# Will this change to a Trainium2 kernel pass its check?

The kernel runs 3 model parts in a row (gemma1b, dsv2, olmo1) on the 8 cores of one Trainium2 chip. It is written with Tile and Bass and kept as a source tree under src/, which a build step joins into one file. The check builds it, runs it in the instruction-level simulator with the race detector on, and compares the outputs with a reference. The source before the change passes.

## The change

~~~diff
--- a/src/gemma1b/turn_x.py
+++ b/src/gemma1b/turn_x.py
@@ -16,13 +16,16 @@
     e = ts(k.dve, out, src, gain, ALU.mult) if kt in SHARE else activate(k, out, src, ACT.Copy, scale=gain)
     k.banks.free[b] = e
     k.m.setdefault("xT", []).append(e)
+def _rest(n):
+    return range(4 * n, min(4 * n + 4, KT))
 def turn_rest(k, n, bank):
-    tiles_ = range(4 * n, min(4 * n + 4, KT))
     k.pe.wait(k.m["x"][2], k.banks.free[bank])
-    for kt in tiles_:
-        t = turn(k, k.banks.turn(bank, 128, 128, 128 * (kt - 4 * n)), k.sb["x_tok"][:, 2, bass.ds(kt, 128, step=KT)], k.c["ident"], mark=kt == tiles_[-1])
-    k.act.wait(t, k.m["g_a"])
-    for kt in tiles_:
+    for kt in _rest(n):
+        k.m["rest", n] = turn(k, k.banks.turn(bank, 128, 128, 128 * (kt - 4 * n)), k.sb["x_tok"][:, 2, bass.ds(kt, 128, step=KT)],
+                              k.c["ident"], mark=kt == _rest(n)[-1])
+def evict_rest(k, n, bank):
+    k.act.wait(k.m["rest", n], k.m["g_a"])
+    for kt in _rest(n):
         src, gain = k.banks.turn(bank, 128, 128, 128 * (kt - 4 * n)), k.g["g_a"][:, kt : kt + 1]
         e = activate(k, k.sb["xT"][:, kt, 256:384], src, ACT.Copy, scale=gain)
     k.banks.free[bank] = e
--- a/src/phases/attention.py
+++ b/src/phases/attention.py
@@ -13,9 +13,9 @@
     inputs.load_tables(k)
     act_tables.use(k, "exp")
     consts.fill(k)
+    inputs.load_own(k)
     inputs.pad(k)
     consts.load_gains(k)
-    inputs.load_own(k)
     consts.load_rotation(k)
     d_inputs.load_small(k)
     consts.load_tables(k)
@@ -27,9 +27,8 @@
     for k0 in (0, 3, 6):
         inputs.load_up(k, "w_gate", 0, k0, k0 + 3)
     inputs.load_x48(k)
-    for k0 in (0, 3, 6):
+    for k0 in (0, 3):
         inputs.load_up(k, "w_up", 0, k0, k0 + 3)
-    inputs.load_up(k, "w_gate", 1, 0, 9)
 def turn_and_project_keys(k):
     warm(k, 8, 5)
     consts.first_gain(k)
@@ -59,35 +58,43 @@
     qkv.project(k, "q", 0)
     qkv.scales(k, "q", 0)
     tables.build_queries(k, 1, 0)
+    turn_x.token_scales(k, 0, 2)
+    warm(k, 2, 6)
     qkv.turn_rotated(k, "k", 0, 0)
+    warm(k, 2, 6)
+    qkv.rotate(k, "q", 0, 0)
     qkv.turn_rotated(k, "k", 1, 1)
-    qkv.rotate(k, "q", 0, 0)
+    qkv.project(k, "v", 0)
+    qkv.values(k, 0)
     turn_x.token_squares(k, 2)
-    turn_x.token_scales(k, 0, 3)
+    qkv.turn_rotated(k, "q", 0, 0)
     turn_x.turn_rest(k, 0, 6)
-    qkv.project(k, "v", 0)
-    qkv.turn_rotated(k, "q", 0, 0)
-    qkv.values(k, 0)
     turn_x.turn_rest(k, 1, 4)
     attend.scores(k, 0, 2)
     attend.softmax(k, 0, 2)
     qkv.project(k, "v", 1)
-    turn_x.turn_rest(k, 2, 6)
     qkv.values(k, 1)
+    turn_x.evict_rest(k, 0, 6)
+    turn_x.evict_rest(k, 1, 4)
+    warm(k, 4, 1)
+    attend.turn_probs(k, 0, 5)
+    turn_x.turn_rest(k, 2, 3)
+    turn_x.evict_rest(k, 2, 3)
+    warm(k, 2, 1)
+    attend.mix(k, 0, 7)
     turn_x.token_ew(k, 2, 3)
-    qkv.project(k, "k", 2)
-    attend.turn_probs(k, 0, 5)
-    qkv.scales(k, "k", 2)
-    attend.mix(k, 0, 7)
-    qkv.project(k, "q", 1)
     out.partial(k, 0, ((0, 0, 3, False), (2, 3, 2, True), (3, 5, 2, False), (5, 7, 2, True)))
 def second_queries(k):
+    qkv.project(k, "k", 2)
+    qkv.scales(k, "k", 2)
+    turn_x.own_ew(k, 1, 7)
     qkv.rotate(k, "k", 2, 1)
-    turn_x.own_ew(k, 1, 7)
+    qkv.project(k, "q", 1)
     tables.build_queries(k, 1, 1)
     qkv.scales(k, "q", 1)
     qkv.rotate(k, "q", 1, 0)
     qkv.project(k, "v", 2)
+    turn_x.token_scales(k, 2, 3)
     qkv.turn_rotated(k, "k", 2, 1)
     qkv.values(k, 2)
     consts.turn_gains(k, 5)
@@ -108,8 +115,9 @@
     first_loads(k)
     turn_and_project_keys(k)
     first_queries(k)
-    inputs.load_up(k, "w_up", 1, 0, 9, k.m["w parts", 0].ready)
-    d_inputs.load_kv(k)
+    inputs.load_up(k, "w_up", 0, 6, 9, k.m["w parts", 0].ready)
+    for name in ("w_gate", "w_up"):
+        inputs.load_up(k, name, 1, 0, 9)
     second_queries(k)
     residual(k)
     act_tables.use(k, "gelu")
--- a/src/phases/mlp.py
+++ b/src/phases/mlp.py
@@ -4,7 +4,8 @@
 from src.gemma1b import attend, finish, inputs, mlp, out
 UP = ((0, 2), (1, 3))
 def stream_for_dsv2(k):
-    inputs.load_down(k, 0, 3, k.m["hT", 1].ready)
+    d_inputs.load_kv(k, k.m["hT", 0])
+    inputs.load_down(k, 0, 3)
     inputs.load_down(k, 3, 7)
     d_inputs.load_tiles(k, "w_q", 0, 16, [k.m["head scale", "q", 1], k.m["xo"]])
     d_inputs.load_tiles(k, "w_lift", 0, 4)
@@ -28,7 +29,7 @@
         up(g, j)
         for step in last_group(k, n):
             step()
-        for i in {2: (0,), 3: (1,), 4: (2, 3), 5: (4, 5), 6: (6,), 7: (7,), 8: (8,)}.get(n, ()):
+        for i in {7: (0, 1), 8: (2, 3), 9: (4,), 10: (5, 6), 11: (7,), 12: (8,)}.get(n, ()):
             fold.fold_tile(k, "wkv", i)
     act_tables.use(k, "exp")
     d_inputs.pad(k, [k.m["x1", 2], k.m["y_attn", 1]])
~~~

## Review

The diff splits turn_rest into a turn and an eviction, moves loads and reorders first_queries. No source line is printed yet beyond the diff. Which files does src/ hold?

~~~text
$ wc -l src/*
    1 src/NAME
  206 src/build.py
    3 src/common/act_tables.py
   37 src/common/arena.py
   10 src/common/banks.py
   85 src/common/consts.py
   28 src/common/exchange.py
   16 src/common/finished.py
   34 src/common/kit.py
   29 src/common/lanes.py
   38 src/common/norms.py
   28 src/common/ops.py
   23 src/common/softmax.py
   16 src/common/stream.py
    7 src/common/warm.py
   32 src/dsv2/attend.py
    9 src/dsv2/config.py
   42 src/dsv2/fold.py
   33 src/dsv2/inputs.py
   37 src/dsv2/lift.py
   66 src/dsv2/mlp.py
   51 src/dsv2/out.py
   29 src/dsv2/plan.py
   53 src/dsv2/project.py
   11 src/dsv2/rows.py
   40 src/gemma1b/attend.py
   10 src/gemma1b/config.py
   39 src/gemma1b/finish.py
   65 src/gemma1b/inputs.py
   61 src/gemma1b/mlp.py
   99 src/gemma1b/out.py
   28 src/gemma1b/plan.py
   64 src/gemma1b/qkv.py
   20 src/gemma1b/tables.py
   70 src/gemma1b/turn_x.py
   31 src/main.py
   57 src/olmo1/attend.py
    3 src/olmo1/config.py
   14 src/olmo1/inputs.py
   14 src/olmo1/keys.py
   19 src/olmo1/out.py
   16 src/olmo1/plan.py
   47 src/olmo1/project.py
  115 src/phases/attention.py
   83 src/phases/dsv2.py
    4 src/phases/keys.py
   88 src/phases/last.py
   62 src/phases/mlp.py
   13 src/schedule.py
 1986 total
~~~

The listing shows src/ with 1986 lines, among them src/phases/attention.py with 115 lines. What is the order of first_loads and first_queries before the change?

~~~text
$ cat -n src/phases/attention.py | sed -n '1,80p'
1	from src.common import act_tables, consts
2	from src.common.warm import warm
3	from src.dsv2 import inputs as d_inputs
4	from src.gemma1b import attend, inputs, out, qkv, tables, turn_x
5	def first_loads(k):
6	    k.read_core_index()
7	    consts.load_ident(k)
8	    inputs.load_x(k, 0)
9	    consts.load_gain(k)
10	    inputs.load_x(k, 1)
11	    inputs.load_head_gains(k)
12	    inputs.load_keys(k)
13	    inputs.load_tables(k)
14	    act_tables.use(k, "exp")
15	    consts.fill(k)
16	    inputs.pad(k)
17	    consts.load_gains(k)
18	    inputs.load_own(k)
19	    consts.load_rotation(k)
20	    d_inputs.load_small(k)
21	    consts.load_tables(k)
22	    k.exchange.prime()
23	    inputs.load_qkv(k, "w_q", k.m["x"][1])
24	    inputs.load_qkv(k, "w_v")
25	    inputs.load_last_x(k)
26	    inputs.load_out(k)
27	    for k0 in (0, 3, 6):
28	        inputs.load_up(k, "w_gate", 0, k0, k0 + 3)
29	    inputs.load_x48(k)
30	    for k0 in (0, 3, 6):
31	        inputs.load_up(k, "w_up", 0, k0, k0 + 3)
32	    inputs.load_up(k, "w_gate", 1, 0, 9)
33	def turn_and_project_keys(k):
34	    warm(k, 8, 5)
35	    consts.first_gain(k)
36	    turn_x.pick(k)
37	    turn_x.token_squares(k, 0)
38	    for kt in range(9):
39	        turn_x.turn_tile(k, kt)
40	        if kt > 2:
41	            qkv.keys(k, kt - 3)
42	        if kt == 2:
43	            turn_x.token_squares(k, 1)
44	            warm(k, 4, 5)
45	        if kt == 4:
46	            tables.spread_gains(k, 1)
47	        if kt > 4:
48	            tables.build_keys(k, 1, kt - 5)
49	    for kt in range(6, 9):
50	        qkv.keys(k, kt)
51	def first_queries(k):
52	    turn_x.token_ew(k, 0, 2)
53	    turn_x.own_ew(k, 0, 7)
54	    warm(k, 4, 5)
55	    qkv.scales(k, "k", 0)
56	    qkv.rotate(k, "k", 0, 0)
57	    qkv.scales(k, "k", 1)
58	    qkv.rotate(k, "k", 1, 1)
59	    qkv.project(k, "q", 0)
60	    qkv.scales(k, "q", 0)
61	    tables.build_queries(k, 1, 0)
62	    qkv.turn_rotated(k, "k", 0, 0)
63	    qkv.turn_rotated(k, "k", 1, 1)
64	    qkv.rotate(k, "q", 0, 0)
65	    turn_x.token_squares(k, 2)
66	    turn_x.token_scales(k, 0, 3)
67	    turn_x.turn_rest(k, 0, 6)
68	    qkv.project(k, "v", 0)
69	    qkv.turn_rotated(k, "q", 0, 0)
70	    qkv.values(k, 0)
71	    turn_x.turn_rest(k, 1, 4)
72	    attend.scores(k, 0, 2)
73	    attend.softmax(k, 0, 2)
74	    qkv.project(k, "v", 1)
75	    turn_x.turn_rest(k, 2, 6)
76	    qkv.values(k, 1)
77	    turn_x.token_ew(k, 2, 3)
78	    qkv.project(k, "k", 2)
79	    attend.turn_probs(k, 0, 5)
80	    qkv.scales(k, "k", 2)
~~~

Lines 51 to 80 show first_queries before the change, with token_scales(k, 0, 3) at line 66 and turn_rest on banks 6, 4 and 6; lines after 80 were not shown. Which engines, waits and banks do the functions of src/gemma1b/turn_x.py use?

~~~text
$ cat -n src/gemma1b/turn_x.py | sed -n '1,70p'
1	import concourse.bass as bass
2	from src.common.kit import ACT, ALU, F32
3	from src.common.ops import activate, copy, mm, rsqrt, ts, turn
4	from src.gemma1b.config import EPS, KT, OWN
5	SHARE = (0, 2, 4, 6, 8)
6	TURN = (0, 7, 6)
7	def turn_tile(k, kt):
8	    b = TURN[kt % 3]
9	    k.pe.wait(k.m["ident"], k.banks.free[b])
10	    for i in range(2):
11	        k.pe.wait(k.m["x"][i])
12	        t = turn(k, k.banks.turn(b, 128, 128, 128 * i), k.sb["x_tok"][:, i, bass.ds(kt, 128, step=KT)], k.c["ident"], mark=i == 1)
13	    out, src, gain = k.sb["xT"][:, kt, 0:256], k.banks.turn(b, 128, 256), k.g["g_a"][:, kt : kt + 1]
14	    lane = k.dve if kt in SHARE else k.act
15	    lane.wait(t, k.m["g_a"])
16	    e = ts(k.dve, out, src, gain, ALU.mult) if kt in SHARE else activate(k, out, src, ACT.Copy, scale=gain)
17	    k.banks.free[b] = e
18	    k.m.setdefault("xT", []).append(e)
19	def turn_rest(k, n, bank):
20	    tiles_ = range(4 * n, min(4 * n + 4, KT))
21	    k.pe.wait(k.m["x"][2], k.banks.free[bank])
22	    for kt in tiles_:
23	        t = turn(k, k.banks.turn(bank, 128, 128, 128 * (kt - 4 * n)), k.sb["x_tok"][:, 2, bass.ds(kt, 128, step=KT)], k.c["ident"], mark=kt == tiles_[-1])
24	    k.act.wait(t, k.m["g_a"])
25	    for kt in tiles_:
26	        src, gain = k.banks.turn(bank, 128, 128, 128 * (kt - 4 * n)), k.g["g_a"][:, kt : kt + 1]
27	        e = activate(k, k.sb["xT"][:, kt, 256:384], src, ACT.Copy, scale=gain)
28	    k.banks.free[bank] = e
29	    k.m.setdefault("xT rest", []).append(e)
30	def pick(k):
31	    k.m["pick"] = copy(k.dve, k.sb.tiny("pick", [128, 64], F32)[:], k.c["ident"][:, bass.ds(k.dve_pid % 2, 64, step=2)])
32	def token_squares(k, i):
33	    sb = k.sb
34	    if i == 0:
35	        sb.tiny("x_ssq", [128, 3], F32)
36	    k.act.wait(k.m["x"][i])
37	    k.m["x_ssq", i] = activate(k, sb["junk"][:, i, :], sb["x_tok"][:, i, :], ACT.Square, accum=sb["x_ssq"][:, i : i + 1])
38	def token_ew(k, i0, i1):
39	    sb, c = k.sb, slice(i0, i1)
40	    if i0 == 0:
41	        for n in ("x_w", "x_r", "x_ew"):
42	            sb.tiny(n, [128, 3], F32)
43	    k.dve.wait([k.m["x_ssq", i] for i in range(i0, i1)])
44	    a = ts(k.dve, sb["x_w"][:, c], sb["x_ssq"][:, c], 1.0 / 1152, ALU.mult, EPS, ALU.add)
45	    k.dve.wait(a)
46	    b = ts(k.dve, sb["x_ew"][:, c], sb["x_w"][:, c], EPS, ALU.mult)
47	    for i in range(i0, i1):
48	        k.m["ew", i] = b
49	def token_scales(k, i0, i1):
50	    sb, r = k.sb, k.sb["x_r"][:, i0:i1]
51	    k.act.wait([k.m["x_ssq", i] for i in range(i0, i1)], k.m["eps"])
52	    e = rsqrt(k, r, r, sb["x_ssq"][:, i0:i1], 1.0 / 1152, sb["eps"][:])
53	    for i in range(i0, i1):
54	        k.m["r", i] = e
55	def own_ew(k, i, bank):
56	    sb, n = k.sb, 64 * (2 - i)
57	    if i == 0:
58	        sb.tiny("q_ew", [128, 2], F32)
59	    out = k.banks.acc(bank, n, 1)
60	    for part, j in enumerate((0, 1) if i == 0 else (2,)):
61	        k.pe.wait(k.m["ew", j], k.m["pick"], k.banks.free[bank])
62	        t = mm(k, out[64 * part : 64 * part + 64, :], sb["pick"][:], sb["x_ew"][:, j : j + 1], True, True, mark=True)
63	    k.dve.wait(t)
64	    k.m["q ew", i] = k.banks.free[bank] = copy(k.dve, sb["q_ew"][0:n, i : i + 1], out)
65	def own_x(k, bank):
66	    k.pe.wait(k.m["x48"], k.banks.free[bank])
67	    for kt in range(KT):
68	        t = turn(k, k.banks.turn(bank, 128, OWN, OWN * kt), k.sb["x48"][:, 128 * kt : 128 * kt + 128], k.c["ident"][0:48, 0:48], mark=kt == KT - 1)
69	    k.dve.wait(t)
70	    k.m["xo"] = k.banks.free[bank] = copy(k.dve, k.sb["xo"][:], k.banks.turn(bank, 128, 432).rearrange("p (k t) -> p k t", k=KT))
~~~

Lines 51 to 80 of src/phases/attention.py left the tail of the file unseen, and that tail holds second_queries. What follows line 80?

~~~text
$ cat -n src/phases/attention.py | sed -n '81,115p'
81	    attend.mix(k, 0, 7)
82	    qkv.project(k, "q", 1)
83	    out.partial(k, 0, ((0, 0, 3, False), (2, 3, 2, True), (3, 5, 2, False), (5, 7, 2, True)))
84	def second_queries(k):
85	    qkv.rotate(k, "k", 2, 1)
86	    turn_x.own_ew(k, 1, 7)
87	    tables.build_queries(k, 1, 1)
88	    qkv.scales(k, "q", 1)
89	    qkv.rotate(k, "q", 1, 0)
90	    qkv.project(k, "v", 2)
91	    qkv.turn_rotated(k, "k", 2, 1)
92	    qkv.values(k, 2)
93	    consts.turn_gains(k, 5)
94	    turn_x.own_x(k, 2)
95	def residual(k):
96	    out.over_heads(k, 0, 0)
97	    out.first_norm(k, 0, 3)
98	    out.second_start(k, 0)
99	    qkv.turn_rotated(k, "q", 1, 0)
100	    out.second_squares(k, 0)
101	    out.second_start(k, 1)
102	    out.second_end(k, 0, 7)
103	    out.second_squares(k, 1)
104	    attend.scores(k, 1, 3)
105	    out.second_end(k, 1, 5)
106	    attend.softmax(k, 1, 3)
107	def gemma1b_attention(k):
108	    first_loads(k)
109	    turn_and_project_keys(k)
110	    first_queries(k)
111	    inputs.load_up(k, "w_up", 1, 0, 9, k.m["w parts", 0].ready)
112	    d_inputs.load_kv(k)
113	    second_queries(k)
114	    residual(k)
115	    act_tables.use(k, "gelu")
~~~

turn_x.py line 28 sets free[bank] only after the evictions. The hazard opened is that banks 6, 4 and 3 may be overwritten between turn and eviction. Which banks do the functions of qkv.py write, and what do they wait on?

~~~text
$ cat -n src/gemma1b/qkv.py | sed -n '1,64p'
1	import concourse.bass as bass
2	from src.common.kit import ACT, ALU, F32
3	from src.common.ops import activate, copy, mm, rsqrt, stt, tt, turn
4	from src.gemma1b.config import KT
5	BANK = {("k", 0): 2, ("k", 1): 3, ("k", 2): 4, ("q", 0): 5, ("q", 1): 6, ("v", 0): 7, ("v", 1): 0, ("v", 2): 1}
6	def _mm(k, what, i, kt):
7	    w, n = k.sb[f"w_{what}"][:, kt, :], _rows(what, i)
8	    if what == "q":
9	        x = k.sb["xT"][:, kt, bass.ds(k.pe_parity + 256 * i, n, step=2)]
10	    else:
11	        x = k.sb["xT"][:, kt, 128 * i : 128 * i + 128]
12	    return mm(k, k.banks.acc(BANK[what, i], n, 256), x, w, kt == 0, kt == KT - 1, mark=kt == KT - 1)
13	def keys(k, kt):
14	    k.pe.wait(k.m["xT"][kt], k.m["w_k"], [k.banks.free[BANK["k", i]] for i in range(2)])
15	    for i in range(2):
16	        k.m["proj", "k", i] = _mm(k, "k", i, kt)
17	def project(k, what, i):
18	    late = i == 2 or (what, i) == ("q", 1)
19	    k.pe.wait(k.m["xT rest" if late else "xT"], k.m[f"w_{what}"], k.banks.free[BANK[what, i]])
20	    for kt in range(KT):
21	        k.m["proj", what, i] = _mm(k, what, i, kt)
22	def values(k, i):
23	    bank = BANK["v", i]
24	    k.act.wait(k.m["proj", "v", i], k.m["r", i])
25	    e = activate(k, k.sb["v"][:, i, :], k.banks.acc(bank, 128, 256), ACT.Copy, scale=k.sb["x_r"][:, i : i + 1])
26	    k.banks.free[bank] = e
27	    k.m.setdefault("v", []).append(e)
28	def _rows(what, i):
29	    return 64 if (what, i) == ("q", 1) else 128
30	def _scale(k, what, i):
31	    n, at = _rows(what, i), i + 3 * (what == "q")
32	    return k.sb["h_ssq"][0:n, at : at + 1], k.sb["h_rr"][0:n, at : at + 1]
33	def scales(k, what, i):
34	    sb, n = k.sb, _rows(what, i)
35	    if "h_ssq" not in sb.tensors:
36	        sb.tiny("h_ssq", [128, 5], F32), sb.tiny("h_rr", [128, 5], F32)
37	    src, (ssq, rr) = k.banks.acc(BANK[what, i], n, 256), _scale(k, what, i)
38	    k.act.wait(k.m["proj", what, i], k.m.get("junk"))
39	    a = k.m["junk"] = activate(k, sb["junk"][0:n, 0, 0:256], src, ACT.Square, accum=ssq)
40	    ew, ew_ready = (sb["x_ew"], k.m["ew", i]) if what == "k" else (sb["q_ew"], k.m["q ew", i])
41	    k.act.wait(a, ew_ready)
42	    k.m["head scale", what, i] = rsqrt(k, rr, rr, ssq, 1.0 / 256, ew[0:n, i : i + 1])
43	def rotate(k, what, i, slot):
44	    sb, dve, pool, n = k.sb, k.dve, k.pool, _rows(what, i)
45	    src, (_, rr) = k.banks.acc(BANK[what, i], n, 256), _scale(k, what, i)
46	    dve.wait(k.m["head scale", what, i], k.m["table", what] if what == "k" else k.m["table", what, i], k.m.get(("t free", slot)))
47	    c, s = "c" + what, "s" + what
48	    t1, t2, kr = sb["t1"][0:n, slot, :], sb["t2"][0:n, slot, :], sb["kr"][0:n, slot, :]
49	    stt(dve, t1, src, rr, sb[c][0:n, i, :], ALU.mult, ALU.mult)
50	    a = stt(dve, t2, src, rr, sb[s][0:n, i, :], ALU.mult, ALU.mult)
51	    k.banks.free[BANK[what, i]] = a
52	    pool.wait(a, k.m.get(("kr free", slot)))
53	    tt(pool, kr[:, 0:128], t1[:, 0:128], t2[:, 128:256], ALU.subtract)
54	    k.m["t free", slot] = k.m["kr", what, i] = tt(pool, kr[:, 128:256], t1[:, 128:256], t2[:, 0:128], ALU.add)
55	def turn_rotated(k, what, i, slot):
56	    sb, n, bank = k.sb, _rows(what, i), BANK[what, i]
57	    k.pe.wait(k.m["kr", what, i], k.banks.free[bank])
58	    for half in (0, 1):
59	        t = turn(k, k.banks.turn(bank, 128, n, n * half), sb["kr"][0:n, slot, 128 * half : 128 * half + 128], k.c["ident"][0:n, 0:n], mark=half == 1)
60	    k.m["kr free", slot] = t
61	    k.dve.wait(t)
62	    e = copy(k.dve, sb[f"{what}T"][:, :, 128 * i : 128 * i + n], k.banks.turn(bank, 128, 2 * n).rearrange("p (h t) -> p h t", h=2))
63	    k.banks.free[bank] = e
64	    k.m.setdefault(f"{what}T", []).append(e)
~~~

The files show banks by number. What stands in the small common file warm.py?

~~~text
$ grep -rnE . src/common/warm.py
1:from src.common.ops import mm
2:def warm(k, n, bank):
3:    k.pe.wait(k.m["ones"], k.banks.free[bank])
4:    ones = k.sb["ones"][:]
5:    for _ in range(n):
6:        t = mm(k, k.banks.acc(bank, 128, 512), ones, ones.unsqueeze(1).to_broadcast([128, 4, 128]), True, True, mark=_ == n - 1)
7:    k.banks.free[bank] = t
~~~

The qkv.py lines gave banks for projections; scores uses bank 2 and mix bank 7 by argument. Which banks does src/gemma1b/attend.py use in scores, softmax, turn_probs and mix, and with which waits?

~~~text
$ cat -n src/gemma1b/attend.py | sed -n '1,40p'
1	from src.common.ops import act_copy, copy, mm, turn
2	from src.common.softmax import row_softmax
3	from src.gemma1b.config import SCALE
4	ROWS = (128, 64)
5	BLOCKS = (2, 3)
6	def scores(k, a, bank):
7	    sb, n, keys = k.sb, ROWS[a], 128 * BLOCKS[a]
8	    k.pe.wait(k.m["kT"][0 : BLOCKS[a]], k.m["qT"][a], k.m["own"], k.banks.free[bank])
9	    s = k.banks.acc(bank, n, keys)
10	    mm(k, s, k.c["ident"][0:n, 0:n], sb["mask"][0:n, a, 0:keys], True, False)
11	    for half in (0, 1):
12	        t = mm(k, s, sb["qT"][:, half, 128 * a : 128 * a + n], sb["kT"][:, half, 0:keys], False, half == 1, mark=half == 1)
13	    k.m["scores", a] = (s, t, sb["prob"][0:n, a, 0:keys], sb["probn"][0:n, a, 0:keys])
14	def softmax(k, a, bank):
15	    (k.m["prob", a],), (k.banks.free[bank],) = row_softmax(k, f"g{a}", [k.m["scores", a]], SCALE)
16	def turn_probs(k, a, bank):
17	    sb, n, blocks = k.sb, ROWS[a], BLOCKS[a]
18	    k.pe.wait(k.m["prob", a], k.banks.free[bank])
19	    for i in range(blocks):
20	        t = turn(k, k.banks.turn(bank, 128, n, n * i), sb["probn"][0:n, a, 128 * i : 128 * i + 128], k.c["ident"][0:n, 0:n], mark=i == blocks - 1)
21	    out, src = sb["probT"][:, 0:blocks, 128 * a : 128 * a + n], k.banks.turn(bank, 128, blocks * n).rearrange("p (i t) -> p i t", i=blocks)
22	    lane = (k.dve, k.act)[a]
23	    lane.wait(t)
24	    k.m["probT", a] = k.banks.free[bank] = copy(lane, out, src) if a == 0 else act_copy(k, out, src)
25	def mix(k, a, bank):
26	    sb, n, blocks = k.sb, ROWS[a], BLOCKS[a]
27	    k.pe.wait(k.m["probT", a], k.m["v"][0:blocks], k.banks.free[bank])
28	    for half in (0, 1):
29	        for i in range(blocks):
30	            t = mm(k, k.banks.acc(bank, 128, n, n * half), sb["v"][:, i, 128 * half : 128 * half + 128],
31	                   sb["probT"][:, i, 128 * a : 128 * a + n], i == 0, i == blocks - 1, mark=i == blocks - 1)
32	    out = sb["mixT"][:, :, 128 * a : 128 * a + n]
33	    if a:
34	        k.act.wait(t)
35	        k.m["mixT", a] = k.banks.free[bank] = act_copy(k, out, k.banks.acc(bank, 128, 2 * n).rearrange("p (h t) -> p h t", h=2))
36	    else:
37	        k.dve.wait(t)
38	        for half in (0, 1):
39	            src = k.banks.acc(bank, 128, n, n * half).rearrange("p (g s t) -> p g s t", g=2, s=8)
40	            k.m["mixT", a] = k.banks.free[bank] = copy(k.dve, out[:, half].rearrange("p (s g t) -> p g s t", s=8, g=2), src)
~~~

Which banks and waits do the spread_gains, build_keys and build_queries of src/gemma1b/tables.py use, and do they touch bank 1, which warm now writes?

~~~text
$ cat -n src/gemma1b/tables.py | sed -n '1,20p'
1	from src.common.kit import ALU
2	from src.common.ops import mm, tt
3	def spread_gains(k, bank):
4	    k.pe.wait(k.m["g_n"], k.m["ones"], k.banks.free[bank])
5	    k.m["head gains"] = mm(k, k.banks.acc(bank, 128, 512), k.sb["ones"][0:1, :], k.sb["head_gains"][0:1, :], True, True, mark=True)
6	def _build(k, bank, first, names, sources, rows, tiles, parts):
7	    gains = k.banks.acc(bank, 128, 256, first)
8	    for part in parts:
9	        i, half = divmod(part, 2)
10	        out, x = k.sb[names[i]][rows, tiles, 128 * half : 128 * half + 128], k.sb[sources[i]][rows, tiles, :]
11	        g = gains[rows, 128 * half : 128 * half + 128].unsqueeze(1).to_broadcast(list(x.shape))
12	        e = tt(k.dve, out, x, g, ALU.mult)
13	    k.banks.free[bank] = e
14	    return e
15	def build_keys(k, bank, part):
16	    k.dve.wait(k.m["head gains"], k.m["cos"])
17	    k.m["table", "k"] = _build(k, bank, 0, ("ck", "sk"), ("cos", "sin"), slice(0, 128), slice(0, 3), [part])
18	def build_queries(k, bank, i):
19	    k.dve.wait(k.m["head gains"], k.m["own"])
20	    k.m["table", "q", i] = _build(k, bank, 256, ("cq", "sq"), ("cos_q", "sin_q"), slice(0, (128, 64)[i]), slice(i, i + 1), range(4))
~~~

tables.py shows spread_gains filling 512 columns of its bank, and build_queries reading columns from 256 after waits on head gains and own; warm(k, 4, 1) and warm(k, 2, 1) fill 512 columns of bank 1. How does banks.py carve a bank?

~~~text
$ grep -rnE . src/common/banks.py
1:from concourse import mybir
2:class Banks:
3:    def __init__(self, nc):
4:        self.f32 = [nc.alloc_psum_tensor(f"bank{b}", [128, 512], mybir.dt.float32) for b in range(8)]
5:        self.bf16 = [t.bitcast(mybir.dt.bfloat16) for t in self.f32]
6:        self.free = [None] * 8
7:    def acc(self, b, n, cols, first=0):
8:        return self.f32[b][0:n, first : first + cols]
9:    def turn(self, b, n, cols, first=0):
10:        return self.bf16[b][0:n, first : first + cols]
~~~

tables.py showed build_queries waiting on head gains, which spread_gains sets with one matmul. Is that matmul issued again in any place of src/ before build_queries for tile 1, and who reads the cq and sq tables?

~~~text
$ grep -rnE 'spread_gains|head gains|build_queries|build_keys|head_gains|"c" \+ what|"table", what|warm\(' src
src/gemma1b/inputs.py:51:def load_head_gains(k):
src/gemma1b/inputs.py:54:        batch.load(k.sb["head_gains"][0:1, 256 * i : 256 * i + 256], k.ins[f"gemma1b_{name}"].rearrange("(a c) -> a c", a=1))
src/gemma1b/tables.py:3:def spread_gains(k, bank):
src/gemma1b/tables.py:5:    k.m["head gains"] = mm(k, k.banks.acc(bank, 128, 512), k.sb["ones"][0:1, :], k.sb["head_gains"][0:1, :], True, True, mark=True)
src/gemma1b/tables.py:15:def build_keys(k, bank, part):
src/gemma1b/tables.py:16:    k.dve.wait(k.m["head gains"], k.m["cos"])
src/gemma1b/tables.py:18:def build_queries(k, bank, i):
src/gemma1b/tables.py:19:    k.dve.wait(k.m["head gains"], k.m["own"])
src/gemma1b/plan.py:11:    at = row("D", 0, ("mask", [128, 2, 384], BF), ("cos", [128, 3, 128], BF), ("sin", [128, 3, 128], BF), ("head_gains", [1, 512], BF),
src/gemma1b/qkv.py:46:    dve.wait(k.m["head scale", what, i], k.m["table", what] if what == "k" else k.m["table", what, i], k.m.get(("t free", slot)))
src/gemma1b/qkv.py:47:    c, s = "c" + what, "s" + what
src/phases/last.py:21:    warm(k, 8, 0)
src/phases/last.py:85:    warm(k, 8, 4)
src/phases/attention.py:11:    inputs.load_head_gains(k)
src/phases/attention.py:34:    warm(k, 8, 5)
src/phases/attention.py:44:            warm(k, 4, 5)
src/phases/attention.py:46:            tables.spread_gains(k, 1)
src/phases/attention.py:48:            tables.build_keys(k, 1, kt - 5)
src/phases/attention.py:54:    warm(k, 4, 5)
src/phases/attention.py:61:    tables.build_queries(k, 1, 0)
src/phases/attention.py:87:    tables.build_queries(k, 1, 1)
src/phases/dsv2.py:53:    warm(k, 6, 2)
src/phases/dsv2.py:69:    warm(k, 3, 0)
src/phases/dsv2.py:76:    warm(k, 3, 0)
src/common/warm.py:2:def warm(k, n, bank):
~~~

attend.py passes row_softmax the scores entry and SCALE and takes free[bank] from its result; its body is unseen. Does src/common/softmax.py subtract the row maximum, which decides between wrong values and inf if the scores grow?

~~~text
$ grep -rnE . src/common/softmax.py
1:from src.common.kit import ACT, ALU, F32
2:from src.common.ops import activate, rowmax, ts
3:def row_softmax(k, name, parts, scale):
4:    top, total = k.sb.tiny(f"{name}_top", [128, len(parts)], F32), k.sb.tiny(f"{name}_sum", [128, len(parts)], F32)
5:    column = lambda t, i, s: t[0 : s.shape[0], i : i + 1]
6:    maxima = []
7:    for i, (s, ready, _, _) in enumerate(parts):
8:        k.dve.wait(ready)
9:        maxima.append(rowmax(k, column(top, i, s), s))
10:    for i, (s, _, _, _) in enumerate(parts):
11:        k.dve.wait(maxima[i])
12:        maxima[i] = ts(k.dve, column(top, i, s), column(top, i, s), -scale, ALU.mult)
13:    reads = []
14:    for i, (s, _, e, _) in enumerate(parts):
15:        k.act.wait(maxima[i])
16:        reads.append(activate(k, e, s, ACT.Exp, scale=scale, bias=column(top, i, s), accum=column(total, i, s)))
17:    done = []
18:    for i, (s, _, e, p) in enumerate(parts):
19:        k.dve.wait(reads[i])
20:        a = k.dve.done(k.nc.vector.reciprocal(column(total, i, s), column(total, i, s)))
21:        k.dve.wait(a)
22:        done.append(ts(k.dve, p, e, column(total, i, s), ALU.mult))
23:    return done, reads
~~~

Softmax subtracts the maximum; spread_gains is called once, at line 46. What does the check report for the changed kernel?

## Verdict

1. The change delays the ACT evictions of turn_rest, reorders first_queries, adds warm(k, 2, 6), warm(k, 4, 1) and warm(k, 2, 1), and moves loads.
2. Banks 6 and 4: between turn and eviction, scores uses bank 2 (attend.py 6-13), v 1 bank 0 (qkv.py 5); nothing read there writes 6 or 4. Bank 3 is evicted at once.
3. Slots: rotate waits on "t free" and "kr free" (qkv.py 46, 52), and the new order keeps turn k 0 before rotate q 0.
4. Bank 1, the heaviest: spread_gains writes its 512 columns once (tables.py 5, attention.py 46). build_queries(k, 1, 1) still reads columns 256 to 511 in second_queries. Before, project v 2 came after it. Now warm, ordered after build_queries(k, 1, 0) by free[1] (warm.py 3), writes 128 products of ones over all 512 columns. DVE reads later, after PE marks awaited by mix, so no race: gains become 128, and cq, sq for query tile 1 are wrong. Softmax subtracts the maximum (softmax.py 9-16), so values likely stay finite.

Forecast: wrong values.

## The check

~~~text
tile_stack_gemma1b_dsv2_olmo1.py: 47 modules, 1840 lines
Relative error of output 0 in the simulator: 4.889e-01
Relative error of output 1 in the simulator: 6.809e-03
Relative error of output 2 in the simulator: 7.753e-03
E   AssertionError: relative error 4.889373e-01 > 2e-2 in output 0
E   assert 0.4889373123600394 < 0.02
1 failed
~~~

## Finding the cause

The check answered with wrong values: output 0 has relative error 4.889e-01, outputs 1 and 2 are at 6.809e-03 and 7.753e-03. The lines read give the bank 1 cause. Does moving the two warm calls to banks 5 and 7 bring output 0 under 2e-2?

The message names output 0 alone, relative error 4.889373e-01 against 2e-2. Bank 1 keeps the head gains: spread_gains fills its 512 columns once (tables.py line 5), and build_queries(k, 1, 1) in second_queries still reads columns 256 to 511 there (tables.py lines 18 to 20). The change added warm(k, 4, 1) and warm(k, 2, 1) to first_queries, between the two build_queries calls. The first of them waits for free[1] (warm.py line 3), the mark of build_queries(k, 1, 0), and the second for the mark of the first; each then writes sums of 128 products of ones, that is 128.0, over all 512 columns. The later wait on head gains is already met, and DVE reads after PE marks awaited by mix, so cq and sq of query tile 1 are built from 128.0, and the second queries, whose scores enter output 0, are wrong.

~~~diff
--- a/src/phases/attention.py
+++ b/src/phases/attention.py
@@ -76,11 +76,11 @@
     qkv.values(k, 1)
     turn_x.evict_rest(k, 0, 6)
     turn_x.evict_rest(k, 1, 4)
-    warm(k, 4, 1)
+    warm(k, 4, 5)
     attend.turn_probs(k, 0, 5)
     turn_x.turn_rest(k, 2, 3)
     turn_x.evict_rest(k, 2, 3)
-    warm(k, 2, 1)
+    warm(k, 2, 7)
     attend.mix(k, 0, 7)
     turn_x.token_ew(k, 2, 3)
     out.partial(k, 0, ((0, 0, 3, False), (2, 3, 2, True), (3, 5, 2, False), (5, 7, 2, True)))
~~~

The check likely passes. Bank 5 is evicted by turn_rotated for q 0 before scores and next written by turn_probs; bank 7 is evicted by values(k, 0) and next written by mix. Both writers wait on free. Output 0 likely falls below 2e-2, as before the change.

~~~text
tile_stack_gemma1b_dsv2_olmo1.py: 47 modules, 1840 lines
Relative error of output 0 in the simulator: 5.175e-03
Relative error of output 1 in the simulator: 6.809e-03
Relative error of output 2 in the simulator: 7.753e-03
1 passed
~~~

The fix was run again with one part left out at a time (lines of the changed kernel):
- src/phases/attention.py:79: needed; without it: E   AssertionError: relative error 4.889373e-01 > 2e-2 in output 0
- src/phases/attention.py:83: needed; without it: E   AssertionError: relative error 4.889373e-01 > 2e-2 in output 0

## Why

The change put warm(k, 4, 1) and warm(k, 2, 1) into first_queries of src/phases/attention.py, between the two build_queries calls. PSUM bank 1 held the head gains that spread_gains wrote once, and build_queries(k, 1, 1) still had to read columns 256 to 511. free[1] carried no mark for that later read, so the wait in warm.py let sums of products of ones overwrite the gains. Output 0 failed at 4.889373e-01; with the warm calls on banks 5 and 7 it passed at 5.175e-03, and leaving out either move alone brought 4.889373e-01 back. No run printed the tables built from bank 1.

In these runs, output 0 failed when a warm call wrote bank 1 between the two build_queries calls, and held when none did.

Read before the verdict: src/phases/attention.py:1-80, src/gemma1b/turn_x.py:1-70, src/phases/attention.py:81-115, src/gemma1b/qkv.py:1-64, src/gemma1b/attend.py:1-40, src/gemma1b/tables.py:1-20.
